# Will this change to a Trainium2 kernel pass its check?

The kernel runs 3 model parts in a row (starcoder3, gmlpb, pe) on the 8 cores of one Trainium2 chip. It is written with Tile and Bass and kept as a source tree under src/, which a build step joins into one file. The check builds it, runs it in the instruction-level simulator with the race detector on, and compares the outputs with a reference. The source before the change passes.

## The change

~~~diff
--- a/src/common/fold.py
+++ b/src/common/fold.py
@@ -1,23 +1,36 @@
-def fold(s, got, p, arrived, ring, extra=()):
-    pe, n, ident = s.pe, got.shape[2], s.c["ident"]
+from src.common.kit import ALU
+MIDDLE = 64
+def build(s):
+    pool, comb = s.pool, s.comb
+    mark = pool.mark(pool.e.memset(comb, 0.0))
+    t = comb[:, MIDDLE : MIDDLE + 16]
+    for r in range(8):
+        pool.wait(mark)
+        mark = pool.mark(pool.e.affine_select(out=t, in_=t, compare_op=ALU.not_equal, fill=1.0, base=-16 * r, pattern=[[-1, 16]], channel_multiplier=1))
+    s.m["comb"] = mark
+def window(s, i, rows):
+    return s.comb[:, MIDDLE - 16 * i : MIDDLE - 16 * i + rows]
+def fold(s, got, tiles, rows, arrived, ring, residual, ready):
+    pe, n = s.pe, got.shape[2]
     b, ps = ring.take(pe)
-    for lhsT, rhs, ready in extra:
-        pe.wait(ready)
-        pe.e.matmul(ps[:p, :n], lhsT=lhsT, rhs=rhs, start=lhsT is extra[0][0], stop=False)
+    o = ps[:rows, :n]
+    pe.wait(ready, s.m["comb"])
+    pe.e.matmul(o, lhsT=s.c["ident"][:rows, :rows], rhs=residual, start=True, stop=False)
     pe.wait(arrived)
-    for r in range(8):
-        last = pe.e.matmul(ps[:p, :n], lhsT=ident[:p, :p], rhs=got[:p, r], start=not extra and r == 0, stop=r == 7)
-    return b, ps[:p, :n], pe.mark(last)
-def fold_halves(s, got, p, n, arrived, ring, bias):
-    pe, ident = s.pe, s.c["ident"]
+    for i in tiles:
+        last = pe.e.matmul(o, lhsT=window(s, i, rows), rhs=got[:, i], start=False, stop=i == tiles[-1])
+    return b, o, pe.mark(last)
+def fold_halves(s, got, tiles, n, arrived, ring, bias):
+    pe, rows = s.pe, 16 * len(tiles)
     ones, row, ready = bias
     b, ps = ring.take(pe)
     pe.wait(ready)
     for h in range(2):
-        pe.e.matmul(ps[64 * h : 64 * h + p, :n], lhsT=ones, rhs=row[:, h * n : (h + 1) * n], start=True, stop=False)
+        pe.e.matmul(ps[64 * h : 64 * h + rows, :n], lhsT=ones[:, :rows], rhs=row[:, h * n : (h + 1) * n], start=True, stop=False)
     pe.wait(*arrived)
-    for r in range(8):
+    for i in tiles:
         for h in range(2):
-            last = pe.e.matmul(ps[64 * h : 64 * h + p, :n], lhsT=ident[:p, :p], rhs=got[:p, r, h * n : (h + 1) * n], start=False, stop=r == 7)
+            o = ps[64 * h : 64 * h + rows, :n]
+            last = pe.e.matmul(o, lhsT=window(s, i, rows), rhs=got[:, i, h * n : (h + 1) * n], start=False, stop=i == tiles[-1])
     return b, ps, pe.mark(last)
 
--- a/src/gmlp/order.py
+++ b/src/gmlp/order.py
@@ -9,7 +9,7 @@
         enter.norm_in(s, b, x, ready)
         fill(s, 2)
         if b == 0:
-            down.own(s, 0, 64, 80, s.down_ring, s.act)
+            down.own(s, 0, range(4, 5), s.down_ring, s.act)
         enter.turn(s, b, ring)
         enter.project(s, b, big)
         if b == 0:
--- a/src/pe/mlp.py
+++ b/src/pe/mlp.py
@@ -1,7 +1,7 @@
 from src.common.fold import fold_halves
 from src.common.kit import ALU, ACT
 from src.pe.config import N, T, D, TILES
-def up(s, ring, between):
+def up(s, ring):
     pe, act, dve, blocks = s.pe, s.act, s.dve, []
     for m in range(4):
         b, ps = ring.take(pe)
@@ -9,8 +9,6 @@
         for k in range(8):
             last = pe.e.matmul(ps[:, :T], lhsT=s.ew["w_up"][:, k, m * 128 : (m + 1) * 128], rhs=s.eh2[:, k], start=k == 0, stop=k == 7)
         blocks.append((b, ps[:, :T], pe.mark(last)))
-        if m == 1:
-            between()
     rstd, shift = s.espread[:, 0], s.espread[:, 1]
     dve.wait(*s.m["spread"], s.m["egw"])
     for m, (b, ps, done) in enumerate(blocks):
@@ -39,11 +37,11 @@
             mark = clock.mark(clock.e.copy(out, ps) if clock is s.act else clock.e.tensor_copy(out, ps))
             ring.give(b, mark)
             marks.append(mark)
-        s.m["egot", j] = s.exchange.scatter(f"edn{j}", s.egot[:48, :, j * 512 : (j + 1) * 512], s.epart[:, :, j * 512 : (j + 1) * 512], "R (S p) i f -> S (i p) R f", marks)
+        s.m["egot", j] = s.exchange.scatter(f"edn{j}", s.egot[:, :, j * 512 : (j + 1) * 512], s.epart[:, :, j * 512 : (j + 1) * 512], "R (S p) i f -> S (R p) i f", marks)
 def own(s, ring):
     dve, marks = s.dve, []
     bias = (s.c["ones"][96:97, :48], s.rows_c[96:97, :], s.m["ebd"])
-    b, ps, mark = fold_halves(s, s.egot[:48], 48, 512, [s.m["egot", 0], s.m["egot", 1]], ring, bias)
+    b, ps, mark = fold_halves(s, s.egot, range(TILES), 512, [s.m["egot", 0], s.m["egot", 1]], ring, bias)
     dve.wait(mark, s.m["els_m"], s.m["ex2s"], *s.m["down_over"])
     out = s.all2[:, :].rearrange("(i s p) f -> s i p f", s=8, p=16)
     for j in range(2):
--- a/src/pe/order.py
+++ b/src/pe/order.py
@@ -10,7 +10,7 @@
     enter.own_columns(s, s.pid["pool"])
     plan.store_y1(s)
     enter.normalise(s, [B(i) for i in (1, 2, 3, 4)])
-    for j in (1, 2, 3):
+    for j in (1, 2, 3, 4):
         down.send(s, j, after=s.m["all1", 0])
     big, small = B(1, 2), B(3, 4)
     sr, tr, mr = B(6, 7), B(3, 4), B(5)
@@ -19,7 +19,6 @@
     v = qkv.block(s, "w_v", big)
     qkv.evacuate(s, "w_q", q, big, small)
     qkv.evacuate(s, "w_v", v, big, small)
-    down.send(s, 4)
     for u in range(9):
         if u < 6:
             attend.scores(s, u, sr)
@@ -34,22 +33,24 @@
     attend.send(s)
     fill(s, 99)
     s.m["down_over"] = [(s.pe, s.pe.n)]
-    for j in (1, 2):
-        down.own(s, j, 0, 80, B(0, 5), s.act)
-    down.send_rows(s, 1)
+    own = lambda j: down.own(s, j, range(5), B(0), s.act)
+    own(1)
+    out.weight_sums(s, B(4))
     for t in range(3):
         out.tile(s, t, B(1, 2))
     out.send_stats(s)
     out.send_x2(s, B(3))
-    for j in (3, 4):
-        down.own(s, j, 0, 80, B(0, 5), s.act)
+    down.send(s, 5)
+    own(2)
+    down.send_rows(s, 1)
+    own(3)
+    out.statistics(s, [B(6), B(7)])
+    mlp.up(s, B(1, 2, 3, 4))
+    out.send_residual(s)
+    own(4)
     down.send_rows(s, 2)
-    down.send(s, 5, after=s.m["eh2"])
-    out.weight_sums(s, B(4))
-    mlp.up(s, B(1, 2, 3, 4), lambda: out.statistics(s, [B(6), B(7)]))
-    out.send_residual(s)
     mlp.down(s, B(4, 5, 6, 7))
-    down.own(s, 5, 0, 80, B(0), s.act)
+    own(5)
     down.send_rows(s, 3)
     mlp.own(s, B(1, 2))
 
--- a/src/pe/plan.py
+++ b/src/pe/plan.py
@@ -20,7 +20,7 @@
     s.ehid = a.take("ehid", [128, 4, T])
     s.ehn = Ring([a.take(f"ehn{i}", [128, 128]) for i in range(2)])
     s.ejunk = region(s, "F", 24 * 1024 + 1792).take("ejunk", [128, 128])
-    s.epart, s.egot, s.y2 = b.take("epart", [128, TILES, D]), b.take("egot", [128, 8, D]), b.take("y2", [48, D])
+    s.epart, s.egot, s.y2 = b.take("epart", [128, TILES, D]), b.take("egot", [128, TILES, D]), b.take("y2", [48, D])
     s.elm = region(s, "E", 28672).take("elm", [48, D])
     s.ebo = region(s, "F", 24 * 1024 + 1536).take("ebo", [1, 128])
     s.all2 = s.nc.dram_tensor("all2", [T, D], s.y2.dtype)
--- a/src/schedule.py
+++ b/src/schedule.py
@@ -31,9 +31,10 @@
     consts.place(s, g)
     vectors.place(s, g)
     s.cos, s.sin = g.take("cos", [128, 640]), g.take("sin", [128, 640])
+    s.comb = g.take("comb", [128, 144])
     s.eps, s.bq_scaled = g.take("eps", [128, 1], F32), g.take("bq_scaled", [128, 3], F32)
     s.ga, s.ba = g.take("ga", [128, 24]), g.take("ba", [128, 24])
-    early = s.early = region(s, "A")
+    early = s.early = region(s, "E")
     s.wide = [early.take(f"wide{i}", [128, 5, 128]) for i in range(2)]
     s.raw_tables = [early.take(n + "_raw", [128, 5, 64]) for n in ("cos", "sin")]
     first.place(s)
--- a/src/star/down.py
+++ b/src/star/down.py
@@ -10,10 +10,9 @@
     one = e.take("part1", [128, TILES, 1024])
     s.bd80 = region(s, "E").take("bd80", [80, D])
     s.part = [region(s, "E", 10240).take("part0", [128, TILES, 512]), one, e.take("part2", [128, TILES, 1536])]
-    s.got = [region(s, "G", s.xown_byte).take("got0", [80, 8, 512])]
-    s.got += [region(s, "D", 8192 * j).take(f"got{j + 1}", [80, 8, 512]) for j in range(3)]
-    s.got += [region(s, "E").take("got4", [80, 8, 512])]
-    s.got += [region(s, "B", 24576).take("got5", [80, 8, 512])]
+    s.got = [region(s, "G", s.xown_byte).take("got0", [128, TILES, 512])]
+    d = region(s, "D")
+    s.got += [d.take(f"got{j}", [128, TILES, 512]) for j in range(1, 6)]
     s.y0 = region(s, "C").take("y0", [80, D])
     s.all0 = [s.nc.dram_tensor(f"all0_{r}", [640, 512 * n], s.y0.dtype) for r, (_, n) in enumerate(ROWS)]
 def load(s, after):
@@ -48,19 +47,17 @@
     at = slice(512 * (j - first), 512 * (j - first) + 512)
     marks = [m for (jj, t), m in s.m["partial", g].items() if jj == j and t0 <= t < t0 + n]
     if (j, t0) == (0, 0):
-        marks.append(s.exchange.signal("free0", [s.m["residual_sent"], *s.m["h_read"]]))
-    if j == 4:
-        marks.append(s.exchange.signal("free4", s.m["part_sent", 1]))
-    out = s.got[j][16 * t0 : 16 * (t0 + n)]
-    mark = s.exchange.scatter(f"dn{j}_{t0}", out, s.part[g][:, t0 : t0 + n, at], "R (S p) i f -> S (i p) R f", [*marks, after])
+        marks.append(s.exchange.signal("free", [s.m["residual_sent"], *s.m["h_read"]]))
+    tiles = slice(t0, t0 + n)
+    mark = s.exchange.scatter(f"dn{j}_{t0}", s.got[j][:, tiles], s.part[g][:, tiles, at], "R (S p) i f -> S (R p) i f", [*marks, after])
     s.m.setdefault(("got", j), []).append(mark)
     s.m.setdefault(("part_sent", g), []).append(s.exchange.read)
-def own(s, j, first, last, ring, clock):
-    js = slice(j * 512, (j + 1) * 512)
-    res = (s.c["ident"][:last, :last], s.x2s.rearrange("p R f -> p (R f)")[:last, js], s.m["x2b"])
-    b, ps, mark = fold(s, s.got[j], last, s.m["got", j], ring, [res])
+def own(s, j, tiles, ring, clock):
+    js, first, rows = slice(j * 512, (j + 1) * 512), 16 * tiles[0], 16 * (tiles[-1] + 1)
+    res = s.x2s.rearrange("p R f -> p (R f)")[:rows, js]
+    b, ps, mark = fold(s, s.got[j], tiles, rows, s.m["got", j], ring, res, s.m["x2b"])
     clock.wait(mark)
-    out, src = s.y0[first:last, js], ps[first:last]
+    out, src = s.y0[first:rows, js], ps[first:]
     done = clock.mark(clock.e.copy(out, src) if clock is s.act else clock.e.tensor_copy(out, src))
     ring.give(b, done)
     s.m["folded", j] = mark
--- a/src/star/order.py
+++ b/src/star/order.py
@@ -1,4 +1,4 @@
-from src.common import consts, rope, vectors
+from src.common import consts, fold, rope, vectors
 from src.common.clock import Count
 from src.common.kit import ACT
 from src.gmlp import plan as gplan
@@ -14,6 +14,7 @@
     s.act.e.activation(s.ln_small[:, 0, 43:44], s.eps, ACT.Sqrt)
     vectors.load(s)
     consts.build(s)
+    fold.build(s)
     s.turn_ring = B(5, 6, 7)
     first.stats(s, 0)
     first.sums_on_act(s, 2)
@@ -136,7 +137,7 @@
     fill(s, 1)
     down.send(s, 0, 4, 1)
     fill(s, 2)
-    down.own(s, 0, 0, 64, s.down_ring, s.act)
+    down.own(s, 0, range(4), s.down_ring, s.act)
 def fill(s, n):
     for _ in range(n):
         j, t = next(s.bulk, (None, None))
~~~

## Review

The diff moves the early region from "A" to "E", places got1 to got5 in one region "D", and takes comb from g. Which tiles are placed in E, D and G across src/?

~~~text
$ grep -rnE 'region\(|def region|early|Arena|xown_byte' src
src/pe/plan.py:7:    f, a, c, b = region(s, "F"), region(s, "A"), region(s, "C", 6144), region(s, "B")
src/pe/plan.py:22:    s.ejunk = region(s, "F", 24 * 1024 + 1792).take("ejunk", [128, 128])
src/pe/plan.py:24:    s.elm = region(s, "E", 28672).take("elm", [48, D])
src/pe/plan.py:25:    s.ebo = region(s, "F", 24 * 1024 + 1536).take("ebo", [1, 128])
src/pe/plan.py:28:    g = region(s, "G", 2304, 4864)
src/pe/plan.py:31:    q = region(s, "G", s.xown_byte, s.xown_byte + 4096)
src/pe/plan.py:32:    r = region(s, "G", s.xown_byte + 8192, s.q_byte)
src/pe/plan.py:33:    s.ewide = [r.take("ewide0", [128, TILES, 128]), region(s, "A", 30592).take("ewide1", [128, TILES, 128])]
src/pe/plan.py:36:    s.etmp = Ring([region(s, "A", 3072 * i).take(f"etmp{i}", [128, 2, T], F32) for i in range(2)])
src/pe/plan.py:37:    s.espread = region(s, "A", 17408).take("espread", [128, 2, T], F32)
src/pe/plan.py:39:    s.ehilo, s.erows = q.take("ehilo", [128, TILES, 2, 2]), region(s, "A", 14336).take("erows", [2, 2, T])
src/pe/plan.py:41:def load_early(s, after):
src/schedule.py:30:    g = s.g = region(s, "G")
src/schedule.py:36:    early = s.early = region(s, "A")
src/schedule.py:37:    s.wide = [early.take(f"wide{i}", [128, 5, 128]) for i in range(2)]
src/schedule.py:38:    s.raw_tables = [early.take(n + "_raw", [128, 5, 64]) for n in ("cos", "sin")]
src/common/arena.py:4:class Arena:
src/common/state.py:2:from src.common.arena import Arena
src/common/state.py:10:        self.arena = Arena(nc, stack)
src/common/plan.py:12:def region(s, span, first=0, last=None):
src/gmlp/plan.py:5:    f, c, a = region(s, "F"), region(s, "C", 6144), region(s, "A")
src/gmlp/plan.py:8:    d = region(s, "D")
src/gmlp/plan.py:10:    old = region(s, "G", s.xown_byte)
src/gmlp/plan.py:19:    s.rows_a, s.rows_c = d.take("rows_a", [128, 1024]), region(s, "D", 28672).take("rows_c", [128, 1024])
src/gmlp/plan.py:20:    s.y1 = region(s, "D", 27648).take("y1", [64, 512])
src/star/down.py:8:    s.wd = region(s, "B").take("wd", [128, 6, D])
src/star/down.py:9:    e = region(s, "E")
src/star/down.py:11:    s.bd80 = region(s, "E").take("bd80", [80, D])
src/star/down.py:12:    s.part = [region(s, "E", 10240).take("part0", [128, TILES, 512]), one, e.take("part2", [128, TILES, 1536])]
src/star/down.py:13:    s.got = [region(s, "G", s.xown_byte).take("got0", [80, 8, 512])]
src/star/down.py:14:    s.got += [region(s, "D", 8192 * j).take(f"got{j + 1}", [80, 8, 512]) for j in range(3)]
src/star/down.py:15:    s.got += [region(s, "E").take("got4", [80, 8, 512])]
src/star/down.py:16:    s.got += [region(s, "B", 24576).take("got5", [80, 8, 512])]
src/star/down.py:17:    s.y0 = region(s, "C").take("y0", [80, D])
src/star/first.py:7:    f, b, d = region(s, "F"), region(s, "B"), region(s, "D")
src/star/first.py:10:    s.wk, s.wv = s.early.take("wk", [128, 24, 32]), s.early.take("wv", [128, 24, 32])
src/star/first.py:12:    s.ln_junk = region(s, "D", 18432).take("ln_junk", [128, D])
src/star/first.py:13:    s.ln_small = s.early.take("ln_small", [128, TILES, 44], F32)
src/star/norm2.py:9:    t = region(s, "G", 2304, 2304 + 2560)
src/star/norm2.py:15:    s.h2 = region(s, "D").take("h2", [128, TILES, 8, 3, 128])
(50 lines in all)
~~~

The lines show region defined at src/common/plan.py:12, with gmlp rows_a in D, y1 at D+27648 and rows_c at D+28672, near the new got1 to got5; the span starts and ten of 50 matches were not shown. What size and start do A, B, D, E and G have, and how are overlaps checked?

~~~text
$ cat -n src/common/plan.py | sed -n '1,60p'
1	from src.common.arena import Region
2	from src.common.kit import KB
3	SPANS = {
4	    "G": (0, 30),
5	    "A": (30, 66),
6	    "B": (66, 102),
7	    "C": (102, 120),
8	    "D": (120, 150),
9	    "E": (150, 180),
10	    "F": (180, 206),
11	}
12	def region(s, span, first=0, last=None):
13	    a, b = SPANS[span]
14	    return Region(s.arena, a * KB + first, a * KB + last if last else b * KB)
~~~

src/common/plan.py:3-14 shows D at 120 to 150 KB, E at 150 to 180 KB, G at 0 to 30 KB, and no overlap check there. The diff puts comb into g in src/schedule.py. What does g hold before and after comb?

~~~text
$ cat -n src/schedule.py | sed -n '1,80p'
1	from contextlib import ExitStack
2	from src.common import consts, vectors
3	from src.common.banks import Banks
4	from src.common.kit import F32
5	from src.common.plan import region
6	from src.common.state import State
7	from src.gmlp import order as gmlp
8	from src.gmlp import plan as gplan
9	from src.pe import order as pe
10	from src.pe import plan as eplan
11	from src.star import attend, down, first, norm2, out, qkv, up
12	from src.star import order as star
13	def run(tc, ins, outs):
14	    with ExitStack() as stack:
15	        s = State(tc, ins, stack)
16	        s.banks = Banks(s.arena)
17	        nc = tc.nc
18	        s.pid = {n: e.partition_id() for n, e in (("sp", nc.sync), ("pool", nc.gpsimd), ("dve", nc.vector), ("act", nc.scalar))}
19	        place(s)
20	        done = {}
21	        with tc.tile_critical(name="all", done=done):
22	            star.front(s)
23	            star.back(s)
24	            gmlp.run(s)
25	            pe.run(s)
26	            finish(s, done)
27	        with tc.If(s.pid["sp"] == 0):
28	            store(tc.nc, s, outs)
29	def place(s):
30	    g = s.g = region(s, "G")
31	    consts.place(s, g)
32	    vectors.place(s, g)
33	    s.cos, s.sin = g.take("cos", [128, 640]), g.take("sin", [128, 640])
34	    s.eps, s.bq_scaled = g.take("eps", [128, 1], F32), g.take("bq_scaled", [128, 3], F32)
35	    s.ga, s.ba = g.take("ga", [128, 24]), g.take("ba", [128, 24])
36	    early = s.early = region(s, "A")
37	    s.wide = [early.take(f"wide{i}", [128, 5, 128]) for i in range(2)]
38	    s.raw_tables = [early.take(n + "_raw", [128, 5, 64]) for n in ("cos", "sin")]
39	    first.place(s)
40	    out.place(s)
41	    norm2.place(s)
42	    s.q_byte = g.at_ - g.first
43	    qkv.place(s)
44	    up.place(s)
45	    attend.place(s)
46	    down.place(s)
47	    gplan.place(s)
48	    eplan.place(s)
49	def finish(s, done):
50	    s.pool.wait(*s.exchange.last)
51	    s.pool.mark(s.pool.e.nop())
52	    shown = {"all2": s.all2, "out1": s.out1, **{("all0", r): t for r, t in enumerate(s.all0)}}
53	    for key, t in shown.items():
54	        count, n = s.m[key]
55	        done[count.sem, n] = [t[:, :]]
56	    rest = [t[:] for t in s.arena.placed]
57	    for e in (s.pe, s.act, s.dve, s.pool):
58	        done[e.sem, e.n] = []
59	    done[s.act.sem, s.act.n] = rest + [b[:] for b in s.arena.banks]
60	def store(nc, s, outs):
61	    for r, (f, n) in enumerate(down.ROWS):
62	        nc.sync.dma_start(out=outs[0][:, f * 512 : (f + n) * 512], in_=s.all0[r][:, :])
63	        if r == 0:
64	            nc.sync.dma_start(out=outs[1], in_=s.out1[:, :])
65	    nc.sync.dma_start(out=outs[2], in_=s.all2[:, :])
~~~

The diff takes comb in src/schedule.py right after cos and sin, so a shift reaches whatever g holds later, but these lines did not show whether consts and vectors end at byte 2304. src/schedule.py:36-48 takes early and calls the other place functions. Which tiles does src/ take from early and g?

~~~text
$ grep -rnE '\bg\.take|s\.g\b|s\.early|xown_byte =|q_byte|region\(s, "E"|region\(s, "[A-G]"\) *$|s\.(wide|raw_tables|bd80|ln_small)\b' src
src/pe/plan.py:7:    f, a, c, b = region(s, "F"), region(s, "A"), region(s, "C", 6144), region(s, "B")
src/pe/plan.py:24:    s.elm = region(s, "E", 28672).take("elm", [48, D])
src/pe/plan.py:29:    s.ecos, s.esin = g.take("ecos", [128, T]), g.take("esin", [128, T])
src/pe/plan.py:30:    s.eraw = [g.take(f"eraw{i}", [128, TILES, 32]) for i in range(2)]
src/pe/plan.py:32:    r = region(s, "G", s.xown_byte + 8192, s.q_byte)
src/schedule.py:30:    g = s.g = region(s, "G")
src/schedule.py:33:    s.cos, s.sin = g.take("cos", [128, 640]), g.take("sin", [128, 640])
src/schedule.py:34:    s.eps, s.bq_scaled = g.take("eps", [128, 1], F32), g.take("bq_scaled", [128, 3], F32)
src/schedule.py:35:    s.ga, s.ba = g.take("ga", [128, 24]), g.take("ba", [128, 24])
src/schedule.py:36:    early = s.early = region(s, "A")
src/schedule.py:37:    s.wide = [early.take(f"wide{i}", [128, 5, 128]) for i in range(2)]
src/schedule.py:38:    s.raw_tables = [early.take(n + "_raw", [128, 5, 64]) for n in ("cos", "sin")]
src/schedule.py:42:    s.q_byte = g.at_ - g.first
src/gmlp/plan.py:5:    f, c, a = region(s, "F"), region(s, "C", 6144), region(s, "A")
src/gmlp/plan.py:8:    d = region(s, "D")
src/star/down.py:9:    e = region(s, "E")
src/star/down.py:11:    s.bd80 = region(s, "E").take("bd80", [80, D])
src/star/down.py:12:    s.part = [region(s, "E", 10240).take("part0", [128, TILES, 512]), one, e.take("part2", [128, TILES, 1536])]
src/star/down.py:15:    s.got += [region(s, "E").take("got4", [80, 8, 512])]
src/star/down.py:20:    s.m["bd80"] = s.stream.load(s.bd80, s.ins[N + "b_down"].partition_broadcast(80), after)
src/star/down.py:28:    s.m["x2b"] = s.dve.mark(s.dve.e.tensor_tensor(x, x, s.bd80, ALU.add))
src/star/first.py:7:    f, b, d = region(s, "F"), region(s, "B"), region(s, "D")
src/star/first.py:10:    s.wk, s.wv = s.early.take("wk", [128, 24, 32]), s.early.take("wv", [128, 24, 32])
src/star/first.py:13:    s.ln_small = s.early.take("ln_small", [128, TILES, 44], F32)
src/star/first.py:36:    dve, act, (_, x, loaded), sm = s.dve, s.act, s.m["x"][t], s.ln_small[:, t]
src/star/first.py:45:    act, (_, x, loaded), sm = s.act, s.m["x"][t], s.ln_small[:, t]
src/star/first.py:50:    dve, act, sm = s.dve, s.act, s.ln_small[:, t]
src/star/first.py:57:    dve, (i, x, _), sm = s.dve, s.m["x"][t], s.ln_small[:, t]
src/star/norm2.py:14:    s.hown = [s.g.take(f"hown{i}", [128, 3, 128]) for i in range(TILES)]
src/star/order.py:14:    s.act.e.activation(s.ln_small[:, 0, 43:44], s.eps, ACT.Sqrt)
src/star/order.py:46:            s.m["tables"] = rope.tables(s, s.raw_tables, s.m["tables_raw"], 5, 64, True, s.wide, s.turn_ring, (s.cos, s.sin))
src/star/order.py:80:    for t, n in zip(s.raw_tables, ("cos", "sin")):
src/star/up.py:7:    q = region(s, "G", s.q_byte)
src/star/attend.py:7:    f = region(s, "F")
src/star/attend.py:11:    e = region(s, "E")
src/star/qkv.py:9:    g = s.g
src/star/qkv.py:10:    s.q, s.k, s.vT, s.v = (g.take(n, sh) for n, sh in (("q", [128, 3, T]), ("k", [128, T]), ("vT", [128, T]), ("v", [128, 5, 128])))
src/star/qkv.py:12:    s.rope_s = Ring([g.take(f"rope_s{i}", [128, 384]) for i in range(4)])
src/star/qkv.py:13:    s.rope_a, s.rope_b = (Ring([g.take(f"rope_{n}{i}", [128, 384]) for i in range(2)]) for n in "ab")
src/star/out.py:6:    c, g = region(s, "C"), s.g
(43 lines in all)
~~~

The lines show early holding wide, raw_tables, wk, wv and ln_small, with rope.tables reading raw_tables at src/star/order.py:46, and attend opening region E at src/star/attend.py:11. Consts and vectors' end at 2304 stays unread. Hazard named: attend's tiles in E may overlap live early tiles. What does attend place in E, and who first writes it after which wait?

~~~text
$ cat -n src/star/attend.py | sed -n '1,62p'
1	from src.common import softmax
2	from src.common.clock import Ring
3	from src.common.plan import region
4	from src.star.config import TILES
5	UNITS = [(t, h) for t in range(TILES) for h in range(3)]
6	def place(s):
7	    f = region(s, "F")
8	    s.soft = softmax.rings(f, "sm", 512)
9	    s.pT = Ring([f.take(f"pT{i}", [128, 4, 3, 128]) for i in range(2)])
10	    s.mix = [f.take(f"mix{t}", [128, 3, 128]) for t in range(TILES)]
11	    e = region(s, "E")
12	    s.mixall = [e.take(f"mixall{t}", [128, 8, 3, 128]) for t in range(TILES)]
13	    s.m["mix_read"] = []
14	def span(t):
15	    first = 0 if t < 4 else 1
16	    return first, t + 1 - first
17	def scores(s, u, ring):
18	    t, h = UNITS[u]
19	    r0, nb = span(t)
20	    n, pe = nb * 128, s.pe
21	    b, ps = ring.take(pe)
22	    need = [s.m["qk", p, j] for p in range(1 if t < 3 else 2) for j in (None, h)]
23	    pe.wait(*need, s.m["diag"], s.m["edge"], s.m["ident"])
24	    pe.e.matmul(ps[:, :n], lhsT=s.q[:, h, t * 128 : (t + 1) * 128], rhs=s.k[:, r0 * 128 : r0 * 128 + n], start=True, stop=False)
25	    if t >= 3:
26	        pe.e.matmul(ps[:, :128], lhsT=s.c["ident"], rhs=s.c["edge"], start=False, stop=False)
27	    last = pe.e.matmul(ps[:, n - 128 : n], lhsT=s.c["ident"], rhs=s.c["diag"], start=False, stop=True)
28	    s.m["s", u] = (b, ps, n, pe.mark(last))
29	def soften(s, u, ring):
30	    b, ps, n, mark = s.m["s", u]
31	    if u == 0:
32	        for e in (s.dve, s.act):
33	            e.wait(s.m["rows_gone"])
34	    s.m["p", u] = softmax.rows(s, b, ps, n, mark, ring, s.soft, s.dve)
35	def turn(s, u, ring):
36	    t, h = UNITS[u]
37	    clock = s.dve if u % 2 and t < 3 else s.act
38	    if h == 0:
39	        s.pT_now, s.m["pT"] = s.pT.open(), []
40	    i, pT, credit = s.pT_now
41	    clock.wait(*credit)
42	    nb = span(t)[1]
43	    s.m["pT"].append(softmax.turn(s, *s.m["p", u], nb, pT[:, :nb, h], ring, clock, s.soft))
44	def product(s, t, ring):
45	    r0, nb = span(t)
46	    pe = s.pe
47	    slot, pT, _ = s.pT_now
48	    b, ps = ring.take(pe)
49	    pe.wait(*s.m["pT"], *(s.m["v", r0 + k] for k in range(nb)))
50	    for k in range(nb):
51	        last = pe.e.matmul(ps[:, :384], lhsT=s.v[:, r0 + k], rhs=pT[:, k], start=k == 0, stop=k == nb - 1)
52	    done = pe.mark(last)
53	    s.pT.give(slot, done)
54	    s.dve.wait(done)
55	    mark = s.dve.mark(s.dve.e.tensor_copy(s.mix[t], ps[:, :384].rearrange("p (h t) -> p h t", h=3)))
56	    ring.give(b, mark)
57	    s.m["mix", t] = mark
58	def send(s, t):
59	    s.m["mixall", t] = s.exchange.gather(f"mix{t}", s.mixall[t], s.mix[t], "R p h t -> S p R h t", [s.m["mix", t]])
60	    s.m["mix_read"].append(s.exchange.read)
~~~

src/star/attend.py:11-12 places mixall0 to mixall4 over E, and the gather at line 59, which writes other cores' mixall, is given just the sender's own mix mark to wait for. Early now lies under mixall0 and mixall1, at 6144 bytes each (8 x 3 x 128 x 2). What does src/star/order.py's front do with early, and which exchange follows the table build?

~~~text
$ cat -n src/star/order.py | sed -n '8,84p'
8	def front(s):
9	    B = s.banks.ring
10	    s.m["eps"] = s.dve.mark(s.dve.e.memset(s.eps, 1e-5))
11	    first.load_first(s)
12	    _small_loads(s)
13	    s.act.wait(s.m["eps"])
14	    s.act.e.activation(s.ln_small[:, 0, 43:44], s.eps, ACT.Sqrt)
15	    vectors.load(s)
16	    consts.build(s)
17	    s.turn_ring = B(5, 6, 7)
18	    first.stats(s, 0)
19	    first.sums_on_act(s, 2)
20	    first.normalise(s, 0)
21	    first.stats(s, 1)
22	    first.turn(s, 0)
23	    first.load_rest(s)
24	    first.normalise(s, 1)
25	    first.stats_from_sums(s, 2)
26	    first.normalise(s, 2)
27	    first.turn(s, 1)
28	    first.turn(s, 2)
29	    qkv.own_weights(s)
30	    first.gain(s, 0)
31	    accs = [B(j).take(s.pe) for j in range(4)]
32	    for k in range(24):
33	        qkv.chunk(s, 0, k, accs)
34	        if k == 0:
35	            first.stats(s, 3)
36	        if k == 4:
37	            first.normalise(s, 3)
38	            first.turn(s, 3)
39	            first.stats(s, 4)
40	        if k == 12:
41	            first.normalise(s, 4)
42	            first.turn(s, 4)
43	            vectors.turn(s, s.turn_ring)
44	            qkv.scale_bias(s)
45	        if k == 16:
46	            s.m["tables"] = rope.tables(s, s.raw_tables, s.m["tables_raw"], 5, 64, True, s.wide, s.turn_ring, (s.cos, s.sin))
47	    out.load(s, s.pid["sp"])
48	    up.load(s, 0, 12, [*s.m["tables"], (s.dve, s.m["xn", 4][1])])
49	    s.m["rows_gone"] = [(s.dve, s.dve.n), (s.pe, s.pe.n)]
50	    first.gain(s, 1, 4)
51	    qkv.send_kv(s, 0, *accs[3], B(3))
52	    for j in range(3):
53	        qkv.evacuate(s, 0, j, *accs[j], B(j))
54	        qkv.rotate(s, 0, j, s.turn_ring)
55	    accs = B(0, 1)
56	    s.score_ring, s.flip_ring, s.mix_ring = B(2, 3, 4), B(5, 6), B(7)
57	    qkv.send_kv(s, 1, *next(qkv.block(s, 1, None, accs)), accs)
58	    for part in qkv.block(s, 1, 0, accs):
59	        pass
60	    up.load(s, 12, 24, [s.m["kv_all", 0], s.m["kv_all", 1]])
61	    qkv.evacuate(s, 1, 0, *part, accs)
62	    qkv.rotate(s, 1, 0, s.flip_ring)
63	    qkv.receive_kv(s, 0)
64	    qkv.rotate(s, 0, None, s.flip_ring)
65	    qkv.turn_v(s, (0, 1, 2), s.flip_ring)
66	    units = _units(s)
67	    for j in (1, 2):
68	        for part in qkv.block(s, 1, j, accs):
69	            next(units)
70	        qkv.evacuate(s, 1, j, *part, accs)
71	        qkv.rotate(s, 1, j, s.flip_ring)
72	    qkv.receive_kv(s, 1)
73	    qkv.rotate(s, 1, None, s.flip_ring)
74	    qkv.turn_v(s, (3, 4), s.flip_ring)
75	    s.attention = units
76	def _small_loads(s):
77	    raw = Count(s.tc, "tables_raw")
78	    for t, n in ((s.ga, "g_a"), (s.ba, "b_a")):
79	        raw.add(s.act.e.dma_start(out=t, in_=s.ins[N + n].rearrange("(p k) -> p k", p=128)), 16)
80	    for t, n in zip(s.raw_tables, ("cos", "sin")):
81	        s.m["tables_raw"] = raw.add(s.act.e.dma_start(out=t, in_=s.ins[N + n].rearrange("(p t) w -> p t w", p=128)), 16)
82	def _units(s):
83	    for u in range(18):
84	        if u < 15:
~~~

src/star/order.py:46-48 shows the table build, then up.load waiting for tables and xn, which are early's old exits in A; kv_all marks gate the second load at line 60. Hazard: wk and wv, now beneath mixall0 and mixall1, may still be read by block 1 at line 57. Who reads wk and wv in src/star/qkv.py, and what do send_kv and receive_kv order?

~~~text
$ cat -n src/star/qkv.py | sed -n '1,80p'
1	from src.common import rope
2	from src.common.banks import half
3	from src.common.clock import Ring
4	from src.common.kit import F32, ALU, ACT
5	from src.common.plan import region
6	from src.common.vectors import col
7	from src.star.config import N, SCALE, T, PASSES
8	def place(s):
9	    g = s.g
10	    s.q, s.k, s.vT, s.v = (g.take(n, sh) for n, sh in (("q", [128, 3, T]), ("k", [128, T]), ("vT", [128, T]), ("v", [128, 5, 128])))
11	    at = g.at_ - g.first
12	    s.rope_s = Ring([g.take(f"rope_s{i}", [128, 384]) for i in range(4)])
13	    s.rope_a, s.rope_b = (Ring([g.take(f"rope_{n}{i}", [128, 384]) for i in range(2)]) for n in "ab")
14	    s.x2s = region(s, "G", at).take("x2s", [80, 8, 384])
15	    c = region(s, "B", 18432)
16	    s.wkv_own = c.take("wkv_own", [128, 24, 64])
17	    s.kv_own = [c.take(f"kv_own{p}", [128, n // 2]) for p, (_, n) in enumerate(PASSES)]
18	    s.kv_all = [c.take(f"kv_all{p}", [128, 2, 2, n // 2]) for p, (_, n) in enumerate(PASSES)]
19	def own_weights(s):
20	    s.dve.wait(*s.m["wkv"])
21	    for i, w in enumerate((s.wk, s.wv)):
22	        s.m["wkv_own"] = s.dve.mark(s.dve.e.tensor_copy(s.wkv_own[:, :, 32 * i : 32 * i + 32], w))
23	def _kv(s, p, k, ps):
24	    n = PASSES[p][1] // 2
25	    w = s.wkv_own[:, k]
26	    for h in range(2):
27	        last = s.pe.e.matmul(ps[64 * h : 64 * h + 64, :n], lhsT=w, rhs=s.hT[p][:, k, h * n : (h + 1) * n], start=k == 0, stop=k == 23)
28	    return last
29	def chunk(s, p, k, accs):
30	    pe = s.pe
31	    pe.wait(s.m["h", p][k], s.m["wkv_own"], s.m["wq"][k])
32	    n = PASSES[p][1]
33	    last = _kv(s, p, k, accs[3][1])
34	    if k == 23:
35	        s.m["kv", p] = pe.mark(last)
36	    for j in range(3):
37	        last = pe.e.matmul(accs[j][1][:, :n], lhsT=s.wq[:, k, j * 128 : (j + 1) * 128], rhs=s.hT[p][:, k], start=k == 0, stop=k == 23)
38	        if k == 23:
39	            s.m["acc", p, j] = pe.mark(last)
40	def block(s, p, j, ring):
41	    pe = s.pe
42	    n = PASSES[p][1]
43	    i, ps = ring.take(pe)
44	    for k in range(24):
45	        pe.wait(s.m["h", p][k])
46	        if j is None:
47	            last = _kv(s, p, k, ps)
48	        else:
49	            last = pe.e.matmul(ps[:, :n], lhsT=s.wq[:, k, j * 128 : (j + 1) * 128], rhs=s.hT[p][:, k], start=k == 0, stop=k == 23)
50	        if j is not None and k % 8 == 7 and k < 23:
51	            yield
52	    s.m[("kv", p) if j is None else ("acc", p, j)] = pe.mark(last)
53	    yield i, ps
54	def send_kv(s, p, i, ps, ring):
55	    n = PASSES[p][1] // 2
56	    s.dve.wait(s.m["kv", p])
57	    mark = s.dve.mark(s.dve.e.tensor_copy(s.kv_own[p], ps[:, :n]))
58	    ring.give(i, mark)
59	    def parts_of(rank):
60	        to = slice(32 * (rank % 4), 32 * (rank % 4) + 32)
61	        return [(s.kv_all[p][to, v, h], s.kv_own[p][64 * h + 32 * v : 64 * h + 32 * v + 32, :]) for v in range(2) for h in range(2)]
62	    s.m["kv_all", p] = s.exchange.to_group(f"kv{p}", parts_of, [mark])
63	    s.m["kv_read", p] = s.exchange.read
64	def receive_kv(s, p):
65	    act, (t0, n) = s.act, PASSES[p]
66	    act.wait(s.m["kv_all", p], s.m["vec"])
67	    whole = s.kv_all[p].rearrange("p v h t -> p v (h t)")
68	    slot, k = s.rope_s.take(act)
69	    mark = act.mark(act.e.activation(k[:, :n], whole[:, 0], ACT.Identity, bias=col(s, N + "b_k"), scale=1.0))
70	    s.m["raw_qk", p, None] = (slot, k, mark)
71	    s.m["vT", p] = act.mark(act.e.activation(s.vT[:, t0 : t0 + n], whole[:, 1], ACT.Identity, bias=col(s, N + "b_v"), scale=1.0))
72	def evacuate(s, p, j, i, ps, ring):
73	    n, act = PASSES[p][1], s.act
74	    act.wait(s.m["acc", p, j], s.m["vec"])
75	    slot, q = s.rope_s.take(act)
76	    mark = act.mark(act.e.activation(q[:, :n], ps[:, :n], ACT.Identity, bias=s.bq_scaled[:, j : j + 1], scale=SCALE))
77	    ring.give(i, mark)
78	    s.m["raw_qk", p, j] = (slot, q, mark)
79	def rotate(s, p, j, ring):
80	    slot, q, mark = s.m["raw_qk", p, j]
~~~

src/star/qkv.py:19-25 copies wk and wv into wkv_own in B, which closes the block 1 hazard, while lines 59-62 send kv through to_group, with slices by rank % 4. If groups hold four cores, a core outside the group may still read early when mix0 lands. Where do to_group, gather, scatter and signal lie?

~~~text
$ grep -rnE 'def (to_group|gather|scatter|signal|take|place|_send|_issue)\b|class |exchange\.(to_group|gather|scatter|signal|[a-z_]+)\(|remote|barrier|wait_ge' src/common
src/common/clock.py:1:class Count:
src/common/clock.py:10:class Clock(Count):
src/common/clock.py:23:                self.e.wait_ge(count.sem, n)
src/common/clock.py:27:class Ring:
src/common/clock.py:30:    def take(self, clock):
src/common/arena.py:4:class Arena:
src/common/arena.py:21:class Region:
src/common/arena.py:24:    def take(self, name, shape, dtype=BF):
src/common/banks.py:2:class Banks:
src/common/banks.py:8:class BankRing:
src/common/banks.py:11:    def take(self, clock):
src/common/stream.py:3:class Stream:
src/common/state.py:6:class State:
src/common/consts.py:9:def place(s, region):
src/common/vectors.py:9:def place(s, region):
src/common/exchange.py:6:class Exchange:
src/common/exchange.py:16:    def _send(self, name, out, in_, after, sizes, **form):
src/common/exchange.py:18:        barrier = {} if self.n else dict(bir_kernel_barrier=ALL)
src/common/exchange.py:21:        self.pool.e.remote_dma_broadcast_einops(out, in_, arrived.sem, lane.sem, sizes=sizes or None, **form, **barrier)
src/common/exchange.py:22:        self.last[i] = self.read = lane.expect(self.pool.e.remote_dma_broadcast_local_sem_inc)
src/common/exchange.py:24:    def signal(self, name, after=()):
src/common/exchange.py:28:        ins = self.pool.e.remote_sem_update_broadcast(arrived.sem, lane.sem).ins
src/common/exchange.py:30:        return arrived.expect(ins.remote_sem_inc())
src/common/exchange.py:31:    def gather(self, name, out, in_, pattern, after=(), **sizes):
src/common/exchange.py:33:    def scatter(self, name, out, in_, pattern, after=(), **sizes):
src/common/exchange.py:37:    def to_group(self, name, parts_of, after=()):
src/common/exchange.py:52:                self.pool.e.remote_dma(out, in_, arrived.sem, lane.sem, peer.pnc, peer.rid, mask)
src/common/softmax.py:4:class Rings:
~~~

The grep points to src/common/exchange.py:16-52, where _send attaches a kernel barrier over ALL just while self.n is zero. Which cores does to_group reach, and does it raise n?

~~~text
$ cat -n src/common/exchange.py | sed -n '1,60p'
1	from concourse.replica_groups import CoreAddress, get_dma_mask_from_physical, logical_to_physical_core_id
2	from src.common.clock import Count
3	ALL = [list(range(8))]
4	LANES = 6
5	ROOT_TOTAL = 96
6	class Exchange:
7	    def __init__(self, tc, pool):
8	        self.tc, self.pool, self.n = tc, pool, 0
9	        self.lanes = [Count(tc, f"sent{i}") for i in range(LANES)]
10	        self.last = [None] * LANES
11	    def _lane(self):
12	        i = self.n % LANES
13	        self.n += 1
14	        self.pool.wait(self.last[i])
15	        return i, self.lanes[i]
16	    def _send(self, name, out, in_, after, sizes, **form):
17	        arrived = Count(self.tc, "x_" + name)
18	        barrier = {} if self.n else dict(bir_kernel_barrier=ALL)
19	        i, lane = self._lane()
20	        self.pool.wait(*after)
21	        self.pool.e.remote_dma_broadcast_einops(out, in_, arrived.sem, lane.sem, sizes=sizes or None, **form, **barrier)
22	        self.last[i] = self.read = lane.expect(self.pool.e.remote_dma_broadcast_local_sem_inc)
23	        return arrived.expect(16)
24	    def signal(self, name, after=()):
25	        arrived = Count(self.tc, "x_" + name)
26	        i, lane = self._lane()
27	        self.pool.wait(*after)
28	        ins = self.pool.e.remote_sem_update_broadcast(arrived.sem, lane.sem).ins
29	        self.last[i] = lane.expect(ins.local_sem_inc())
30	        return arrived.expect(ins.remote_sem_inc())
31	    def gather(self, name, out, in_, pattern, after=(), **sizes):
32	        return self._send(name, out, in_, after, sizes, repeat=pattern)
33	    def scatter(self, name, out, in_, pattern, after=(), **sizes):
34	        return self._send(name, out, in_, after, sizes, rearrange=pattern)
35	    def to_root(self, name, out_of, in_, after=()):
36	        return self._direct(name, lambda rank: [(0, out_of(rank), in_)], 16, ROOT_TOTAL, after)
37	    def to_group(self, name, parts_of, after=()):
38	        near = lambda rank: [(4 * (rank // 4) + r, out, in_) for out, in_ in parts_of(rank) for r in range(4)]
39	        n = 16 * len(near(0))
40	        return self._direct(name, near, n, n, after)
41	    def _direct(self, name, sends_of, most, total, after):
42	        arrived = Count(self.tc, "x_" + name)
43	        i, lane = self._lane()
44	        self.pool.wait(*after)
45	        local, arrivals = {}, [0] * 8
46	        for arm in self.pool.e.switch_core_id():
47	            rank, base = arm.logical % 8, arm.logical - arm.logical % 8
48	            engines = 0
49	            for to, out, in_ in sends_of(rank):
50	                phys = logical_to_physical_core_id(base + to, arm.node_id_4)
51	                peer, mask = CoreAddress.from_physical(phys), get_dma_mask_from_physical(arm.pa.phys, phys)
52	                self.pool.e.remote_dma(out, in_, arrived.sem, lane.sem, peer.pnc, peer.rid, mask)
53	                engines += mask.bit_count()
54	                if rank not in local:
55	                    arrivals[to] += mask.bit_count()
56	            local[rank] = engines
57	            if engines < most:
58	                self.pool.e.nop().then_inc(lane.sem, most - engines)
59	            if total == ROOT_TOTAL and rank:
60	                self.pool.e.nop().then_inc(arrived.sem, total)
~~~

src/common/exchange.py:37-40 limits to_group to four cores (4 * (rank // 4) + r), it raises n, and line 18 adds the barrier just when n is zero; where the first exchange stands was not shown. Does an exchange over eight cores precede the mix gather, and where is attend.send reached?

~~~text
$ grep -rnE 'exchange\.(gather|scatter|signal|to_)|attend\.send|attend\.(product|scores)|s\.attention|xown|[qgtc]\.take|wave|kernel_barrier' src/star
src/star/down.py:13:    s.got = [region(s, "G", s.xown_byte).take("got0", [80, 8, 512])]
src/star/down.py:23:    s.m["x2s"] = s.exchange.scatter("x2", s.x2s, s.x2, "R (S p) i f -> S (i p) R f", [s.m["x2", t] for t in range(TILES)])
src/star/down.py:34:    b, ps = ring.take(pe)
src/star/down.py:51:        marks.append(s.exchange.signal("free0", [s.m["residual_sent"], *s.m["h_read"]]))
src/star/down.py:53:        marks.append(s.exchange.signal("free4", s.m["part_sent", 1]))
src/star/down.py:55:    mark = s.exchange.scatter(f"dn{j}_{t0}", out, s.part[g][:, t0 : t0 + n, at], "R (S p) i f -> S (i p) R f", [*marks, after])
src/star/down.py:72:    s.m["all0", r] = s.exchange.to_root(f"y0_{r}", lambda rank: out[rank], s.y0[:, f * 512 : (f + w) * 512], ready)
src/star/first.py:69:    b, ps = s.turn_ring.take(s.pe)
src/star/norm2.py:10:    s.norm_st = t.take("norm_st", [128, TILES, 2], F32)
src/star/norm2.py:11:    s.norm_got = [t.take(f"norm_got{i}", [128, 8, 2], F32) for i in range(TILES)]
src/star/norm2.py:12:    s.norm_c = [t.take(f"norm_c{i}", [128, 7], F32) for i in range(TILES)]
src/star/norm2.py:13:    s.hn = Ring([t.take(f"hn{i}", [128, 384]) for i in range(2)])
src/star/norm2.py:14:    s.hown = [s.g.take(f"hown{i}", [128, 3, 128]) for i in range(TILES)]
src/star/norm2.py:17:    s.m["stats", t] = s.exchange.gather(f"st{t}", s.norm_got[t], s.norm_st[:, t], "R p t -> S p R t", [s.m["x2", t]])
src/star/norm2.py:27:    b, ps = ring.take(pe)
src/star/norm2.py:37:    s.m["h2", t] = s.exchange.gather(f"h{t}", s.h2[:, t], s.hown[t], "R p h t -> S p R h t", [mark])
src/star/order.py:75:    s.attention = units
src/star/order.py:85:            attend.scores(s, u, s.score_ring)
src/star/order.py:88:            attend.product(s, (u - 5) // 3 + 0, s.mix_ring)
src/star/order.py:89:            attend.send(s, (u - 5) // 3)
src/star/order.py:97:        next(s.attention)
src/star/order.py:100:            next(s.attention, None)
src/star/up.py:8:    s.hid = q.take("hid", [128, 6, T])
src/star/up.py:15:    b, ps = ring.take(pe)
src/star/attend.py:21:    b, ps = ring.take(pe)
src/star/attend.py:48:    b, ps = ring.take(pe)
src/star/attend.py:59:    s.m["mixall", t] = s.exchange.gather(f"mix{t}", s.mixall[t], s.mix[t], "R p h t -> S p R h t", [s.m["mix", t]])
src/star/qkv.py:10:    s.q, s.k, s.vT, s.v = (g.take(n, sh) for n, sh in (("q", [128, 3, T]), ("k", [128, T]), ("vT", [128, T]), ("v", [128, 5, 128])))
src/star/qkv.py:12:    s.rope_s = Ring([g.take(f"rope_s{i}", [128, 384]) for i in range(4)])
src/star/qkv.py:13:    s.rope_a, s.rope_b = (Ring([g.take(f"rope_{n}{i}", [128, 384]) for i in range(2)]) for n in "ab")
src/star/qkv.py:16:    s.wkv_own = c.take("wkv_own", [128, 24, 64])
src/star/qkv.py:17:    s.kv_own = [c.take(f"kv_own{p}", [128, n // 2]) for p, (_, n) in enumerate(PASSES)]
src/star/qkv.py:18:    s.kv_all = [c.take(f"kv_all{p}", [128, 2, 2, n // 2]) for p, (_, n) in enumerate(PASSES)]
src/star/qkv.py:43:    i, ps = ring.take(pe)
src/star/qkv.py:62:    s.m["kv_all", p] = s.exchange.to_group(f"kv{p}", parts_of, [mark])
src/star/qkv.py:91:    i, ps = ring.take(s.pe)
src/star/out.py:7:    s.wo = c.take("wo", [128, 24, 384])
src/star/out.py:8:    s.xown_byte = g.at_ - g.first
src/star/out.py:9:    s.xown = g.take("xown", [128, TILES, 384])
src/star/out.py:10:    s.x2 = g.take("x2", [128, TILES, 384])
(44 lines in all)
~~~

The printed matches under src/star/ show no eight-core exchange before the mix gather, though 40 of 44 matches were displayed; attend.send is at order.py:89, xown at out.py:9 and hid at up.py:8. Following rope.tables from order.py:46: which engines read raw_tables and wide, and does any line signal other cores afterwards?

~~~text
$ cat -n src/common/rope.py | sed -n '1,40p'
1	from src.common.banks import half
2	from src.common.kit import ALU
3	def tables(s, raws, loaded, tiles, width, twice, wides, ring, outs):
4	    dve, pe, act, marks = s.dve, s.pe, s.act, []
5	    dve.wait(loaded)
6	    for raw, w in zip(raws, wides):
7	        if twice:
8	            parts = [w[:, :, h * width : (h + 1) * width] for h in range(2)]
9	        else:
10	            v = w.rearrange("p t (h c two) -> p t h c two", h=2, two=2)
11	            parts = [v[:, :, h, :, e] for h in range(2) for e in range(2)]
12	        for part in parts:
13	            mark = dve.mark(dve.e.tensor_copy(part, raw))
14	        marks.append(mark)
15	    for w, out, mark in zip(wides, outs, list(marks)):
16	        b, ps = ring.take(pe)
17	        pe.wait(mark, s.m["ident"])
18	        for t in range(tiles):
19	            last = pe.e.transpose(half(ps)[:, t * 128 : (t + 1) * 128], w[:, t], s.c["ident"])
20	        act.wait(pe.mark(last))
21	        src = half(ps)[:, : tiles * 128].rearrange("f (t p) -> f t p", t=tiles)
22	        marks.append(act.mark(act.e.copy(out.rearrange("f (p t) -> f t p", t=tiles), src)))
23	        ring.give(b, marks[-1])
24	    return marks
25	def apply(s, rot, rot_ready, q, ready, cos, sin, tables, out, ring, temps):
26	    dve, pe, n = s.dve, s.pe, q.shape[1]
27	    b, ps = ring.take(pe)
28	    pe.wait(ready, rot_ready)
29	    turned = pe.mark(pe.e.matmul(ps[:, :n], lhsT=rot, rhs=q, start=True, stop=True))
30	    i, a = temps[0].take(dve)
31	    dve.wait(ready, *tables)
32	    m1 = dve.mark(dve.e.tensor_tensor(a[:, :n], q, cos, ALU.mult))
33	    j, c = temps[1].take(dve)
34	    dve.wait(turned)
35	    m2 = dve.mark(dve.e.tensor_tensor(c[:, :n], ps[:, :n], sin, ALU.mult))
36	    ring.give(b, m2)
37	    dve.wait(m1, m2)
38	    done = dve.mark(dve.e.tensor_tensor(out, a[:, :n], c[:, :n], ALU.add))
39	    temps[0].give(i, done)
40	    temps[1].give(j, done)
~~~

src/common/rope.py:5-24 reads raw_tables on dve and wide on pe and has no line that signals another core, so the early hazard stays unclosed. Still open is D: got4 and got5 now reach its bytes 15360 to 25600 (5 x 512 x 2 each). What does src/gmlp/plan.py place in D beside them, as found at its lines 8, 19 and 20?

~~~text
$ cat -n src/gmlp/plan.py | sed -n '1,60p'
1	from src.common.kit import BF, F32, rows
2	from src.common.plan import region
3	from src.gmlp.config import N
4	def place(s):
5	    f, c, a = region(s, "F"), region(s, "C", 6144), region(s, "A")
6	    s.win = [f.take("win0", [128, 4, 3072]), a.take("win1", [128, 4, 3072])]
7	    s.wout = [c.take("wout0", [128, 12, 512]), a.take("wout1", [128, 12, 512])]
8	    d = region(s, "D")
9	    s.wpos_raw = d.take("wpos_raw", [128, 4, 512])
10	    old = region(s, "G", s.xown_byte)
11	    s.posT = [old.take(f"posT{b}", [128, 4, 512]) for b in (0, 1)]
12	    s.gX = d.take("gX", [64, 512], F32)
13	    s.gxn, s.ghT = d.take("gxn", [64, 512]), d.take("ghT", [128, 4, 64])
14	    s.uv = d.take("uv", [128, 1536])
15	    s.sv, s.mixed = d.take("sv", [128, 4, 192]), d.take("mixed", [128, 4, 192])
16	    s.gate, s.gpT = d.take("gate", [64, 8, 192]), d.take("gpT", [128, 12, 64])
17	    s.gs = [d.take(f"gs{b}", [128, 192]) for b in (0, 1)]
18	    s.bs = [d.take(f"bs{b}", [128, 192]) for b in (0, 1)]
19	    s.rows_a, s.rows_c = d.take("rows_a", [128, 1024]), region(s, "D", 28672).take("rows_c", [128, 1024])
20	    s.y1 = region(s, "D", 27648).take("y1", [64, 512])
21	    s.gsm, s.gtmp = d.take("gsm", [128, 48], F32), d.take("gtmp", [64, 512], F32)
22	    s.bin_rows, s.bout_rows = [s.rows_a, s.rows_c], [s.rows_a[96:97, :512], s.rows_a[96:97, 512:]]
23	def load_first(s, after):
24	    st, ins = s.stream, s.ins
25	    s.m["win", 0] = st.slices(s.win[0], rows(ins[N + "w_in0"]), 1, after)
26	    s.m["wout", 0] = st.slices(s.wout[0], rows(ins[N + "w_out0"]), 6)
27	def _rows(s, out, b):
28	    return [s.stream.load(out[32 * i : 32 * i + 1, :], b[i * 1024 : (i + 1) * 1024].unsqueeze(0)) for i in range(3)]
29	def load_second(s, up_over, quiet):
30	    st, ins = s.stream, s.ins
31	    s.sp.wait(*up_over)
32	    s.m["bin", 0] = _rows(s, s.rows_a, ins[N + "b_in0"])
33	    s.sp.wait(*quiet)
34	    s.m["wpos", 0] = st.load(s.wpos_raw, rows(ins[N + "w_pos0"]))
35	    s.m["bout"] = [st.load(s.bout_rows[b], ins[N + f"b_out{b}"].unsqueeze(0)) for b in (0, 1)]
36	    s.m["gsbs"] = []
37	    for b in (0, 1):
38	        s.m["gsbs"] += [st.load(s.gs[b], ins[N + f"g_s{b}"].partition_broadcast(128)), st.load(s.bs[b], ins[N + f"b_s{b}"].partition_broadcast(128))]
39	    load_win1(s, (0, 1), None)
40	def load_win1(s, ks, after):
41	    s.sp.wait(after)
42	    w = rows(s.ins[N + "w_in1"])
43	    for k in ks:
44	        s.m.setdefault(("win", 1), []).append(s.stream.load(s.win[1][:, k : k + 1], w[:, k : k + 1]))
45	def load_rest1(s):
46	    s.m["bin", 1] = _rows(s, s.rows_c, s.ins[N + "b_in1"])
47	    s.m["wpos", 1] = s.stream.load(s.wpos_raw, rows(s.ins[N + "w_pos1"]), s.m["pos_turned", 0])
48	    s.m["wout", 1] = s.stream.slices(s.wout[1], rows(s.ins[N + "w_out1"]), 6)
~~~

src/gmlp/plan.py:8-21 stacks gmlp's D tiles up to byte 24256 (gtmp last), with y1 at 27648 and rows_c at 28672, so got5's end at 25600 misses y1 and rows_c; the cross-core order of the D sends stays open. The early tiles under mixall keep no printed cross-core guard. Does the check report a race there?

## Verdict

1. src/schedule.py:36 moves early (wide, raw_tables, wk, wv, ln_small) from A to E, under mixall0 and mixall1 (src/star/attend.py:11-12, 6144 bytes each).
2. Before, early lay in A. up.load at src/star/order.py:48 waits locally for tables and xn 4 before loading; that load is local.
3. Now the gather at src/star/attend.py:59 lets each core write mixall0 on eight cores, waiting for its own mix mark.
4. kv comes before it, but to_group (src/common/exchange.py:37-40) reaches four cores. A core of ranks 0 to 3 can send mix0 while a core of ranks 4 to 7 still reads raw_tables on dve or wide on pe (src/common/rope.py:5-19), or wk and wv on dve (src/star/qkv.py:19-22). Line 18 of exchange.py gives a barrier just at n zero; kv0 and kv1 likely raised n already.
5. Within one group, wkv_own precedes kv in the DVE order, so wk and wv are closed there; block 1 reads wkv_own, in B.
6. Comb and window select p % 16 correctly, so the fold's arithmetic closes. G's comb adds 288 bytes (144 x 2); the fit is likely, not fully read.
7. got1 to got5 end at 25600 in D, below y1 at 27648. Their order against other cores' gmlp reads and the new send places were not closed.
8. The risk that weighs most is step 4: remote writes and early reads have no order, a data race.

Forecast: data race.

## The check

~~~text
tile_stack_starcoder3_gmlpb_pe.py: 39 modules, 1719 lines
E   concourse.bass_interp.WorkerRaceCondition: Worker process crashed during simulation: 1 (exit code 1), 2 (exit code 1), 3 (exit code 1), 4 (exit code 1), 5 (exit code 1), 6 (exit code 1), 7 (exit code 1), 8 (exit code 1)
E   Worker 1 raised bass_rust.RaceCondition: Multi-core race on timed_kernel/mixall0_193: prior op issued by core 0, current op issued by core 4 (detected on core 0)
E   WRITE(timed_kernel/mixall0_193) without proper synchronization with prior op READ(timed_kernel/cos_raw_119) which is core 0 DVE instruction #59, but this WRITE is only synchronized with core 0 DVE instructions through #0.
E   Prior Instruction I-807 : DVE TensorCopy out=[dt.bfloat16@timed_kernel/wide0_117_set+64:[[640, 128], [128, 5], [1, 64]]] in=[dt.bfloat16@timed_kernel/cos_raw_119_set:[[320, 128], [1, 320]]]  update:S[dve]++1 layer=timed_kernel
E   Current Instruction I-18648 :  PL RemoteDMABroadcastHostgenTriggerAnt wait:S[dve]>=88 out=[dt.bfloat16@timed_kernel/mixall0_193_set:[[3072, 128], [1, 3072]]] in=[dt.bfloat16@timed_kernel/mix0_188_set:[[384, 128], [1, 384]]] contiguous_bytes=768 remote_sem=126 remote_sem_name=x_mix0 local_sem_update=SyncUpdate(sync_type='semaphore', id=118, ant_name='sent2', update_mode='sem-add-imm', update_value=16, update_reg=None) src_stride_d=0 src_stride_i=262144 src_stride_j=0 dst_stride_s=768 dst_stride_i=262144 dst_stride_j=0 dim_i=128 dim_j=1 dst_shared=False cce=0 cce_dtype=0 replica_group_size=8 port_peer_only=False  layer=timed_kernel
E   Prior READ AP: PhysicalAccessPattern(ap=[[320, 128], [1, 320]], offset=0, dtype=dt.bfloat16, dynamic_ap_info=None, memref='timed_kernel/cos_raw_119', memsetref='timed_kernel/cos_raw_119_set', shape_register=None, bass_ap=None)
E   Current WRITE AP: PhysicalAccessPattern(ap=[[3072, 128], [1, 384]], offset=1536, dtype=dt.bfloat16, dynamic_ap_info=None, memref='timed_kernel/mixall0_193', memsetref='timed_kernel/mixall0_193_set', shape_register=None, bass_ap=None)
E   Shadow view of prior READ:8
E   Shadow view of current WRITE:674
E   Prior Instruction Traceback:
E     File "test_sim_stack_starcoder3_gmlpb_pe.py", line 1161, in test_tile_stack_starcoder3_gmlpb_pe
E       _rtest()
E     File "test_sim_stack_starcoder3_gmlpb_pe.py", line 867, in test_tile_stack_starcoder3_gmlpb_pe
E       _ret = tile_stack_starcoder3_gmlpb_pe_kernel(tc, ins, outs)
E     File "src/main.py:17, in tile_stack_starcoder3_gmlpb_pe_kernel
E       schedule__run(tc, {k: whole(v) for k, v in ins.items()}, [whole(o) for o in outs])
E     File "src/schedule.py:22, in schedule__run
E       star_order__front(s)
E     File "src/star/order.py:47, in star_order__front
E       s.m["tables"] = common_rope__tables(s, s.raw_tables, s.m["tables_raw"], 5, 64, True, s.wide, s.turn_ring, (s.cos, s.sin))
E     File "src/common/rope.py:13, in common_rope__tables
E       mark = dve.mark(dve.e.tensor_copy(part, raw))
E   Current Instruction Traceback:
E     File "test_sim_stack_starcoder3_gmlpb_pe.py", line 1161, in test_tile_stack_starcoder3_gmlpb_pe
E       _rtest()
E     File "test_sim_stack_starcoder3_gmlpb_pe.py", line 867, in test_tile_stack_starcoder3_gmlpb_pe
E       _ret = tile_stack_starcoder3_gmlpb_pe_kernel(tc, ins, outs)
E     File "src/main.py:17, in tile_stack_starcoder3_gmlpb_pe_kernel
E       schedule__run(tc, {k: whole(v) for k, v in ins.items()}, [whole(o) for o in outs])
E     File "src/schedule.py:22, in schedule__run
E       star_order__front(s)
E     File "src/star/order.py:70, in star_order__front
E       next(units)
E     File "src/star/order.py:90, in star_order___units
E       star_attend__send(s, (u - 5) // 3)
E     File "src/star/attend.py:59, in star_attend__send
E       s.m["mixall", t] = s.exchange.gather(f"mix{t}", s.mixall[t], s.mix[t], "R p h t -> S p R h t", [s.m["mix", t]])
E     File "src/common/exchange.py:32, in gather
E       return self._send(name, out, in_, after, sizes, repeat=pattern)
E     File "src/common/exchange.py:21, in _send
E       self.pool.e.remote_dma_broadcast_einops(out, in_, arrived.sem, lane.sem, sizes=sizes or None, **form, **barrier)
E     File "concourse/bass.py", line 830, in remote_dma_broadcast_einops
E   (The other workers' errors are in this exception's `raised`, and on stderr.)
1 failed
~~~

## Finding the cause

The check answered that the forecast of a race holds: worker 1 reports core 4's mixall0 write against core 0's DVE read of cos_raw at src/common/rope.py:13, and eight workers crashed. Do the other workers in check.log name the same pair, or a second tile such as got4 or got5?

~~~text
$ grep -rnE 'Race(Condition)?:|without proper synchronization|Multi-core race' check.log
31:bass_rust.RaceCondition: Multi-core race on timed_kernel/mixall0_193: prior op issued by core 0, current op issued by core 4 (detected on core 0)
97:bass_rust.RaceCondition: Multi-core race on timed_kernel/mixall0_193: prior op issued by core 3, current op issued by core 4 (detected on core 3)
163:bass_rust.RaceCondition: Multi-core race on timed_kernel/mixall0_193: prior op issued by core 6, current op issued by core 3 (detected on core 6)
229:bass_rust.RaceCondition: Multi-core race on timed_kernel/mixall0_193: prior op issued by core 1, current op issued by core 4 (detected on core 1)
295:bass_rust.RaceCondition: Multi-core race on timed_kernel/mixall0_193: prior op issued by core 7, current op issued by core 3 (detected on core 7)
361:bass_rust.RaceCondition: Multi-core race on timed_kernel/mixall0_193: prior op issued by core 2, current op issued by core 4 (detected on core 2)
427:bass_rust.RaceCondition: Multi-core race on timed_kernel/mixall0_193: prior op issued by core 4, current op issued by core 3 (detected on core 4)
493:bass_rust.RaceCondition: Multi-core race on timed_kernel/mixall0_193: prior op issued by core 5, current op issued by core 3 (detected on core 5)
557:E   concourse.bass_interp.WorkerRaceCondition: Worker process crashed during simulation: 1 (exit code 1), 2 (exit code 1), 3 (exit code 1), 4 (exit code 1), 5 (exit code 1), 6 (exit code 1), 7 (exit code 1), 8 (exit code 1)
558:E   Worker 1 raised bass_rust.RaceCondition: Multi-core race on timed_kernel/mixall0_193: prior op issued by core 0, current op issued by core 4 (detected on core 0)
559:E   WRITE(timed_kernel/mixall0_193) without proper synchronization with prior op READ(timed_kernel/cos_raw_119) which is core 0 DVE instruction #59, but this WRITE is only synchronized with core 0 DVE instructions through #0.
~~~

The verdict output puts mixall0 on early bytes in E, but does not settle the D hazard left open for got1 to got5. From the diff's src/star/down.py hunks: which marks precede the D sends?

~~~text
$ cat -n src/star/down.py | sed -n '1,75p'
1	from src.common.fold import fold
2	from src.common.kit import ALU, rows
3	from src.common.plan import region
4	from src.star.config import N, CHUNKS, TILES, D
5	GROUPS = ((0, 1), (1, 2), (3, 3))
6	ROWS = ((0, 1), (1, 2), (3, 2), (5, 1))
7	def place(s):
8	    s.wd = region(s, "B").take("wd", [128, 6, D])
9	    e = region(s, "E")
10	    one = e.take("part1", [128, TILES, 1024])
11	    s.bd80 = region(s, "E").take("bd80", [80, D])
12	    s.part = [region(s, "E", 10240).take("part0", [128, TILES, 512]), one, e.take("part2", [128, TILES, 1536])]
13	    s.got = [region(s, "G", s.xown_byte).take("got0", [128, TILES, 512])]
14	    d = region(s, "D")
15	    s.got += [d.take(f"got{j}", [128, TILES, 512]) for j in range(1, 6)]
16	    s.y0 = region(s, "C").take("y0", [80, D])
17	    s.all0 = [s.nc.dram_tensor(f"all0_{r}", [640, 512 * n], s.y0.dtype) for r, (_, n) in enumerate(ROWS)]
18	def load(s, after):
19	    s.m["bd80"] = s.stream.load(s.bd80, s.ins[N + "b_down"].partition_broadcast(80), after)
20	    s.m["wd"] = s.stream.slices(s.wd, rows(s.ins[N + "w_down"]), 1)
21	def send_residual(s):
22	    s.m["x2s"] = s.exchange.scatter("x2", s.x2s, s.x2, "R (S p) i f -> S (i p) R f", [s.m["x2", t] for t in range(TILES)])
23	    s.m["residual_sent"] = s.exchange.read
24	def add_bias(s):
25	    x = s.x2s.rearrange("p R f -> p (R f)")
26	    s.dve.wait(s.m["x2s"], s.m["bd80"])
27	    s.m["x2b"] = s.dve.mark(s.dve.e.tensor_tensor(x, x, s.bd80, ALU.add))
28	def partial(s, j, t, ring, clock):
29	    pe = s.pe
30	    g = next(i for i, (f, n) in enumerate(GROUPS) if f <= j < f + n)
31	    at = 512 * (j - GROUPS[g][0])
32	    c = next(i for i, (f, n) in enumerate(CHUNKS) if f <= t < f + n)
33	    b, ps = ring.take(pe)
34	    pe.wait(s.m["hid", c])
35	    for k in range(6):
36	        pe.wait(s.m["wd"][k])
37	        last = pe.e.matmul(ps, lhsT=s.hid[:, k, t * 128 : (t + 1) * 128], rhs=s.wd[:, k, j * 512 : (j + 1) * 512], start=k == 0, stop=k == 5)
38	    done = pe.mark(last)
39	    over = (s.m["mixall_read"], s.m.get("x2b"), s.m["part_sent", 0] if g == 2 else None)
40	    clock.wait(done, *over)
41	    out = s.part[g][:, t, at : at + 512]
42	    mark = clock.mark(clock.e.copy(out, ps) if clock is s.act else clock.e.tensor_copy(out, ps))
43	    ring.give(b, mark)
44	    s.m.setdefault(("partial", g), {})[j, t] = mark
45	def send(s, j, t0=0, n=TILES, after=None):
46	    g, first = next((i, f) for i, (f, w) in enumerate(GROUPS) if f <= j < f + w)
47	    at = slice(512 * (j - first), 512 * (j - first) + 512)
48	    marks = [m for (jj, t), m in s.m["partial", g].items() if jj == j and t0 <= t < t0 + n]
49	    if (j, t0) == (0, 0):
50	        marks.append(s.exchange.signal("free", [s.m["residual_sent"], *s.m["h_read"]]))
51	    tiles = slice(t0, t0 + n)
52	    mark = s.exchange.scatter(f"dn{j}_{t0}", s.got[j][:, tiles], s.part[g][:, tiles, at], "R (S p) i f -> S (R p) i f", [*marks, after])
53	    s.m.setdefault(("got", j), []).append(mark)
54	    s.m.setdefault(("part_sent", g), []).append(s.exchange.read)
55	def own(s, j, tiles, ring, clock):
56	    js, first, rows = slice(j * 512, (j + 1) * 512), 16 * tiles[0], 16 * (tiles[-1] + 1)
57	    res = s.x2s.rearrange("p R f -> p (R f)")[:rows, js]
58	    b, ps, mark = fold(s, s.got[j], tiles, rows, s.m["got", j], ring, res, s.m["x2b"])
59	    clock.wait(mark)
60	    out, src = s.y0[first:rows, js], ps[first:]
61	    done = clock.mark(clock.e.copy(out, src) if clock is s.act else clock.e.tensor_copy(out, src))
62	    ring.give(b, done)
63	    s.m["folded", j] = mark
64	    s.m["y0", j] = [*s.m.get(("y0", j), []), done]
65	def send_rows(s, r):
66	    f, w = ROWS[r]
67	    out = s.all0[r][:, :].rearrange("(i s p) f -> s i p f", s=8, p=16)
68	    ready = [s.m["y0", j] for j in range(f, f + w)]
69	    s.m["all0", r] = s.exchange.to_root(f"y0_{r}", lambda rank: out[rank], s.y0[:, f * 512 : (f + w) * 512], ready)
~~~

check.log names a race on mixall0 for eight workers, the printed lines name the cos_raw read for worker 1, and no got tile is printed; src/star/down.py:52 sends D after the marks and after. Restoring early to A is one candidate. From the diff's src/pe/order.py hunk: in the changed order, which marks does each send use?

~~~text
$ cat -n src/pe/order.py | sed -n '1,70p'
1	from src.common import consts
2	from src.pe import attend, enter, mlp, out, plan, qkv
3	from src.star import down
4	from src.star.order import fill
5	def run(s):
6	    B = s.banks.ring
7	    consts.build_late(s)
8	    qkv.tables(s, B(1, 2))
9	    fill(s, 3)
10	    enter.own_columns(s, s.pid["pool"])
11	    plan.store_y1(s)
12	    enter.normalise(s, [B(i) for i in (1, 2, 3, 4)])
13	    for j in (1, 2, 3, 4):
14	        down.send(s, j, after=s.m["all1", 0])
15	    big, small = B(1, 2), B(3, 4)
16	    sr, tr, mr = B(6, 7), B(3, 4), B(5)
17	    k, q = qkv.block(s, "w_k", big), qkv.block(s, "w_q", big)
18	    qkv.evacuate(s, "w_k", k, big, small)
19	    v = qkv.block(s, "w_v", big)
20	    qkv.evacuate(s, "w_q", q, big, small)
21	    qkv.evacuate(s, "w_v", v, big, small)
22	    for u in range(9):
23	        if u < 6:
24	            attend.scores(s, u, sr)
25	            attend.soften(s, u, sr)
26	        if u == 1:
27	            qkv.turn_v(s, small)
28	            fill(s, 1)
29	        if u in (5, 8):
30	            attend.product(s, (u - 5) // 3, mr)
31	        if 2 <= u < 8:
32	            attend.turn(s, u - 2, tr)
33	    attend.send(s)
34	    fill(s, 99)
35	    s.m["down_over"] = [(s.pe, s.pe.n)]
36	    own = lambda j: down.own(s, j, range(5), B(0), s.act)
37	    own(1)
38	    out.weight_sums(s, B(4))
39	    for t in range(3):
40	        out.tile(s, t, B(1, 2))
41	    out.send_stats(s)
42	    out.send_x2(s, B(3))
43	    down.send(s, 5)
44	    own(2)
45	    down.send_rows(s, 1)
46	    own(3)
47	    out.statistics(s, [B(6), B(7)])
48	    mlp.up(s, B(1, 2, 3, 4))
49	    out.send_residual(s)
50	    own(4)
51	    down.send_rows(s, 2)
52	    mlp.down(s, B(4, 5, 6, 7))
53	    own(5)
54	    down.send_rows(s, 3)
55	    mlp.own(s, B(1, 2))
~~~

The cure restores early to A, so tiles that fill A after early matter. From src/star/order.py:48, up.load fills from tables and xn marks: which lines place or load tiles in region A?

~~~text
$ grep -rnE 'region\(s, "A"|def load|up\.load|s\.m\["tables"\]|rows_gone|all1|s\.wup|w_up' src
src/main.py:6:    spec = {s + n: (None, _8) for n in ("w_q", "w_k", "w_v", "w_o", "w_up")}
src/main.py:11:    spec |= {p + n: (None, _8) for n in ("w_q", "w_k", "w_v", "w_o", "w_up")}
src/pe/mlp.py:8:        pe.wait(s.m["e", "w_up"], s.m["eh2"])
src/pe/mlp.py:10:            last = pe.e.matmul(ps[:, :T], lhsT=s.ew["w_up"][:, k, m * 128 : (m + 1) * 128], rhs=s.eh2[:, k], start=k == 0, stop=k == 7)
src/pe/order.py:14:        down.send(s, j, after=s.m["all1", 0])
src/pe/plan.py:7:    f, a, c, b = region(s, "F"), region(s, "A"), region(s, "C", 6144), region(s, "B")
src/pe/plan.py:8:    s.ew = {n: f.take("e" + n, [128, k, m]) for n, k, m in (("w_k", 8, 128), ("w_q", 8, 128), ("w_v", 8, 128), ("w_o", 8, 128), ("w_up", 8, 512), ("w_down", 4, D))}
src/pe/plan.py:9:    s.all1 = c.take("all1", [128, 4, 512])
src/pe/plan.py:33:    s.ewide = [r.take("ewide0", [128, TILES, 128]), region(s, "A", 30592).take("ewide1", [128, TILES, 128])]
src/pe/plan.py:36:    s.etmp = Ring([region(s, "A", 3072 * i).take(f"etmp{i}", [128, 2, T], F32) for i in range(2)])
src/pe/plan.py:37:    s.espread = region(s, "A", 17408).take("espread", [128, 2, T], F32)
src/pe/plan.py:39:    s.ehilo, s.erows = q.take("ehilo", [128, TILES, 2, 2]), region(s, "A", 14336).take("erows", [2, 2, T])
src/pe/plan.py:41:def load_early(s, after):
src/pe/plan.py:46:def load(s, names, after):
src/pe/plan.py:50:def load_scale(s, out, name, after):
src/pe/plan.py:53:    s.m["out1"] = s.stream.load(s.out1[:, :].rearrange("(i p) f -> p i f", p=128), s.all1, [s.m["all1", 0], s.m["all1", 3]])
src/pe/enter.py:7:    from_ = s.all1[:, 0:TILES, s.ds((pid % 4) * 128, 128)]
src/pe/enter.py:8:    s.pool.wait(s.m["all1", 0], s.m["block1_over"])
src/pe/enter.py:12:    dve.wait(s.m["all1", 0], s.m["block1_over"])
src/pe/enter.py:14:        last = dve.e.bn_stats(s.eln[:, t, 0:6], s.all1[:, t])
src/pe/enter.py:22:        mark = dve.mark(dve.e.tensor_scalar(xn, s.all1[:, t], s.eln[:, t, 6:7], s.esmall[:, 0, t : t + 1], ALU.subtract, ALU.mult))
src/pe/out.py:45:    pe.wait(ready, s.m["e", "w_up"])
src/pe/out.py:48:            last = pe.e.matmul(ps[:, 2 * m : 2 * m + 2], lhsT=s.ew["w_up"][:, k, m * 128 : (m + 1) * 128], rhs=s.egb[:, k], start=k == 0, stop=k == 7)
src/common/stream.py:8:    def load(self, out, in_, after=()):
src/common/vectors.py:12:def load(s):
src/build.py:158:def load(name):
src/gmlp/order.py:38:    eplan.load(s, ("w_up", "w_down"), s.m["all1", 0])
src/gmlp/gate.py:63:        out, in_ = s.all1[:, first : first + n], s.y1[16 * first : 16 * (first + n)]
src/gmlp/gate.py:64:        s.m["all1", first] = s.exchange.gather(f"y1_{first}", out, in_, "R (i p) f -> S (R p) i f", [ready], p=16)
src/gmlp/plan.py:5:    f, c, a = region(s, "F"), region(s, "C", 6144), region(s, "A")
src/gmlp/plan.py:23:def load_first(s, after):
src/gmlp/plan.py:29:def load_second(s, up_over, quiet):
src/gmlp/plan.py:40:def load_win1(s, ks, after):
src/gmlp/plan.py:45:def load_rest1(s):
src/star/down.py:18:def load(s, after):
src/star/first.py:14:def load_first(s):
src/star/first.py:21:def load_rest(s):
src/star/order.py:47:            s.m["tables"] = rope.tables(s, s.raw_tables, s.m["tables_raw"], 5, 64, True, s.wide, s.turn_ring, (s.cos, s.sin))
src/star/order.py:49:    up.load(s, 0, 12, [*s.m["tables"], (s.dve, s.m["xn", 4][1])])
src/star/order.py:50:    s.m["rows_gone"] = [(s.dve, s.dve.n), (s.pe, s.pe.n)]
(47 lines in all)
~~~

src/pe/order.py:13-14 now sends j 4 at once after the gather of y1_0 (gate.py:64), while src/star/down.py:48 collects just the partial marks already present. Restoring early should close the printed race; a short mark list would open another. How many fill units precede line 13, and in what order does bulk give j and t?

~~~text
$ grep -rnE 'fill\(|bulk|CHUNKS =|TILES =' src
src/pe/config.py:2:T, D, TILES = 384, 1024, 3
src/pe/order.py:9:    fill(s, 3)
src/pe/order.py:28:            fill(s, 1)
src/pe/order.py:34:    fill(s, 99)
src/common/consts.py:2:def fill(s, t, value, *cuts):
src/common/consts.py:14:    s.m["ident"] = fill(s, t["ident"], 0.0, (eq, 1.0, 0, [[-1, 128]], 1))
src/common/consts.py:15:    s.m["ones"] = fill(s, t["ones"], 1.0)
src/common/consts.py:16:    s.m["rot_half"] = fill(s, t["rot_half"], 0.0, (eq, -1.0, -64, [[-1, 128]], 1), (eq, 1.0, 64, [[-1, 128]], 1))
src/common/consts.py:17:    s.m["diag"] = fill(s, t["diag"], 0.0, (ge, -1e30, 0, [[-1, 128]], 1))
src/common/consts.py:18:    s.m["edge"] = fill(s, t["edge"], 0.0, (gt, -1e30, 0, [[1, 128]], -1))
src/gmlp/order.py:10:        fill(s, 2)
src/gmlp/order.py:23:        fill(s, 4)
src/gmlp/order.py:28:        fill(s, 3 if b else 2)
src/star/config.py:3:TILES = 5
src/star/config.py:7:CHUNKS = ((0, 2), (2, 3))
src/star/order.py:136:    s.bulk = iter([(0, 4)] + [(j, t) for j in range(1, 6) for t in range(5)])
src/star/order.py:137:    fill(s, 1)
src/star/order.py:139:    fill(s, 2)
src/star/order.py:141:def fill(s, n):
src/star/order.py:143:        j, t = next(s.bulk, (None, None))
~~~

src/star/order.py:48-49 in the changed tree gates up.load on tables and xn 4; what up.load fills in A is not yet shown. From src/star/up.py:7-8, found earlier: where do the up weights lie, and do they wait for the early readers?

~~~text
$ cat -n src/star/up.py | sed -n '1,30p'
1	from src.common.kit import ACT, rows
2	from src.common.plan import region
3	from src.common.vectors import col
4	from src.star.config import N, CHUNKS, T
5	def place(s):
6	    s.wu = region(s, "A").take("wu", [128, 24, 768])
7	    q = region(s, "G", s.q_byte)
8	    s.hid = q.take("hid", [128, 6, T])
9	def load(s, first, last, after):
10	    s.m["wu"] = [*s.m.get("wu", []), *s.stream.slices(s.wu[:, first:last], rows(s.ins[N + "w_up"])[:, first:last], 4, after)]
11	def block(s, c, m, ring):
12	    f, n = CHUNKS[c]
13	    t0, w = f * 128, n * 128
14	    pe, act = s.pe, s.act
15	    b, ps = ring.take(pe)
16	    pe.wait(*(s.m["h2", t] for t in range(f, f + n)))
17	    for k in range(24):
18	        pe.wait(s.m["wu"][k])
19	        last = pe.e.matmul(ps[:, :w], lhsT=s.wu[:, k, m * 128 : (m + 1) * 128], rhs=s.h2[:, f : f + n, k // 3, k % 3], start=k == 0, stop=k == 23)
20	    done = pe.mark(last)
21	    act.wait(done)
22	    s.m["hid", c] = act.mark(act.e.activation(s.hid[:, m, t0 : t0 + w], ps[:, :w], ACT.Gelu_apprx_tanh, bias=col(s, N + "b_up", m), scale=1.0))
23	    ring.give(b, s.m["hid", c])
~~~

src/star/up.py:6-10 puts wu over A and loads slices 0 to 12 after order.py:49's tables and xn 4, a core-local order. Bulk has 26 units by order.py:136; those before pe/order.py:13 depend on loops not yet shown. In src/gmlp/order.py, do the fills at lines 10, 23 and 28 run once or per block?

~~~text
$ cat -n src/gmlp/order.py | sed -n '1,45p'
1	from src.gmlp import enter, gate, plan, pos
2	from src.pe import plan as eplan
3	from src.star import down
4	from src.star.order import fill
5	def run(s):
6	    ring, big = s.banks.ring(1, 2), s.banks.ring(3, 4)
7	    x, ready = s.y0[:64, :512], list(s.m["y0", 0])
8	    for b in (0, 1):
9	        enter.norm_in(s, b, x, ready)
10	        fill(s, 2)
11	        if b == 0:
12	            down.own(s, 0, range(4, 5), s.down_ring, s.act)
13	        enter.turn(s, b, ring)
14	        enter.project(s, b, big)
15	        if b == 0:
16	            win0_over = (s.pe, s.pe.n)
17	        pos.turn(s, b, ring, s.act)
18	        enter.send_side(s, b)
19	        if b == 0:
20	            plan.load_win1(s, (2,), s.m["sv"])
21	        else:
22	            eplan.load(s, ("w_o",), s.m["sv"])
23	        fill(s, 4)
24	        gate.mix(s, b, big)
25	        if b == 0:
26	            plan.load_win1(s, (3,), s.m["gate"])
27	            plan.load_rest1(s)
28	        fill(s, 3 if b else 2)
29	        out = (s.gX, s.y1)[b]
30	        ready = [gate.leave(s, b, ring, x, out)]
31	        if b == 0:
32	            down.send_rows(s, 0)
33	            s.sp.wait(win0_over, (s.pe, s.pe.n))
34	            eplan.load(s, ("w_k", "w_q"), None)
35	        x = out
36	    eplan.load(s, ("w_v",), s.m["gate"])
37	    gate.send(s, ready[0])
38	    eplan.load(s, ("w_up", "w_down"), s.m["all1", 0])
39	    eplan.load_scale(s, s.els, "ls_a", None)
40	    eplan.load_scale(s, s.elm, "ls_m", None)
41	    s.m["block1_over"] = [(s.pe, s.pe.n), (s.dve, s.dve.n), (s.act, s.act.n)]
~~~

src/gmlp/order.py:8-28 runs fills of 2, 4, 2 and 2, 4, 3; with 3 from src/star/order.py and 3 from src/pe/order.py:9 that is 23 units, where 21 are needed through j 4, so send 4's mark list closes. With early back in A, does the whole check pass?

Core 4's gather of mix0 (src/star/attend.py:59) writes core 0's mixall0 while core 0's DVE read of cos_raw at src/common/rope.py:13 is not ordered before it. The change's line early = s.early = region(s, "E") in src/schedule.py laid wide, raw_tables, wk, wv and ln_small under mixall0 and mixall1. Ranks 0 to 3 and 4 to 7 exchange kv just within their own groups (src/common/exchange.py:38), so core 4 reaches mix0 with core 0's DVE known through #0. In A the next tenant is wu (src/star/up.py:6), loaded by its own core after tables and xn 4 (src/star/order.py:49). The fold, comb and got tiles in D do not need early in E, so the cure returns early to A.

~~~diff
--- a/src/schedule.py
+++ b/src/schedule.py
@@ -34,7 +34,7 @@
     s.comb = g.take("comb", [128, 144])
     s.eps, s.bq_scaled = g.take("eps", [128, 1], F32), g.take("bq_scaled", [128, 3], F32)
     s.ga, s.ba = g.take("ga", [128, 24]), g.take("ba", [128, 24])
-    early = s.early = region(s, "E")
+    early = s.early = region(s, "A")
     s.wide = [early.take(f"wide{i}", [128, 5, 128]) for i in range(2)]
     s.raw_tables = [early.take(n + "_raw", [128, 5, 64]) for n in ("cos", "sin")]
     first.place(s)
~~~

The mixall0 race should disappear, because early is again followed in A by a local load that waits for tables and xn 4. The check likely passes; the remaining risk is a further race on got1 to got5 in D or a bank order in src/pe/order.py that the first race hid.

~~~text
tile_stack_starcoder3_gmlpb_pe.py: 39 modules, 1719 lines
Relative error of output 0 in the simulator: 5.228e-03
Relative error of output 1 in the simulator: 7.730e-03
Relative error of output 2 in the simulator: 8.410e-03
1 passed
~~~

## Why

The change placed early in region E (src/schedule.py), so cos_raw lay under mixall0 (src/star/attend.py:11-12). The gather at attend.py:59 writes mixall0 on all eight cores and is given the sender's own mix mark, while the kv exchange before it stays inside groups of four (src/common/exchange.py:38). The check raised RaceCondition: core 4's write was ordered after core 0's DVE instructions through #0, and the read of cos_raw at src/common/rope.py:13 was #59. The eight mixall0 races in check.log each pair a core of ranks 0 to 3 with one of ranks 4 to 7. Returning early to A, with the rest of the change kept, passed.

In these runs, early held in A, where wu's local load waits for tables and xn 4, and failed in E, where cores of the other kv group write mixall0.

Read before the verdict: src/common/plan.py:1-60, src/schedule.py:1-80, src/star/attend.py:1-62, src/star/order.py:8-84, src/star/qkv.py:1-80, src/common/exchange.py:1-60, src/common/rope.py:1-40, src/gmlp/plan.py:1-60.
